# Will this change to a Trainium2 kernel pass its check?

The kernel runs 3 model parts in a row (vith, minicpm2, bitnet) on the 8 cores of one Trainium2 chip. It is written with Tile and Bass and kept as a source tree under src/, which a build step joins into one file. The check builds it, runs it in the instruction-level simulator with the race detector on, and compares the outputs with a reference. The source before the change passes.

## The change

~~~diff
--- a/src/common/norm.py
+++ b/src/common/norm.py
@@ -28,7 +28,7 @@
     nc, tiles, n = k.nc, x.shape[1], x.shape[2]
     sq, xg = (flat(k.sb[f"nm_{kind}_{tag}"], tiles, n) for kind in ("sq", "xg"))
     mean = k.bank(BANK, 128, n)
-    wait(nc.tensor, k.act, x16_at)
+    wait(nc.tensor, k.dve, x16_at)
     v = column_sums(k, mean, x16, range(tiles))
     wait(nc.vector, k.dve, x_at)
     wait(nc.vector, k.pe, v)
--- a/src/common/partial.py
+++ b/src/common/partial.py
@@ -1,6 +1,6 @@
 from src.common.matmul import pipeline
 from src.common.section import wait
-def project(k, part, out, tiles, lhs, rhs, steps, banks, reads):
+def project(k, part, out, tiles, lhs, rhs, steps, banks, reads, every=None):
     nc, w = k.nc, part.width
     view = out.rearrange("p r (t n) -> p r t n", n=w)
     each = min(4, 512 // part.count)
@@ -11,6 +11,6 @@
         wait(engine, k.pe, v)
         dst = view[:, :, cuts[g][0] : cuts[g][-1] + 1, :]
         return line, line.mark(copy(dst, ps.rearrange("p (t r n) -> p r t n", t=len(cuts[g]), n=w)))
-    yield from pipeline(k, groups, banks, take)
+    yield from pipeline(k, groups, banks, take, every)
     k.finish(pe=[*banks, *reads], dve=[*banks, *k.named(out)], act=[*banks, *k.named(out)])
 
--- a/src/common/residual.py
+++ b/src/common/residual.py
@@ -9,14 +9,11 @@
         mm = nc.tensor.matmul(ps, lhsT=k.sb["ident"][:], rhs=rs[:, r, :], start=r == 0, stop=r == CORES - 1)
     v = k.pe.mark(mm)
     wait(nc.vector, k.pe, v)
-    out = x if keep else copy16
-    v = k.dve.mark(nc.vector.scalar_tensor_tensor(out, ps.rearrange("p (t n) -> p t n", n=n), scale, x, op0=ALU.mult, op1=ALU.add))
-    k.finish(pe=[bank, "ident", *k.named(rs)], dve=[bank, *k.named(x, out)])
-    copied = 0
-    if keep and copy16 is not None:
-        wait(nc.scalar, k.dve, v)
-        copied = k.act.mark(nc.scalar.copy(copy16, x))
-        k.finish(act=k.named(x, copy16))
+    x_at = copy_at = 0
+    for out in ([copy16] if copy16 is not None else []) + ([x] if keep else []):
+        v = k.dve.mark(nc.vector.scalar_tensor_tensor(out, ps.rearrange("p (t n) -> p t n", n=n), scale, x, op0=ALU.mult, op1=ALU.add))
+        x_at, copy_at = (v, copy_at) if out is x else (x_at, v)
+    k.finish(pe=[bank, "ident", *k.named(rs)], dve=[bank, *k.named(x, *([copy16] if copy16 is not None else []))])
     yield
-    return v, copied
+    return x_at, copy_at
 
--- a/src/main.py
+++ b/src/main.py
@@ -14,7 +14,7 @@
     nc = tc.nc
     arena = Arena(nc, consts.ENTRIES + vectors.ENTRIES + norm.ENTRIES + vith.ENTRIES + minicpm2.ENTRIES + bitnet.ENTRIES, STAGES)
     k = Kernel(tc, ins, outs, arena)
-    k.dram = {"v_out": nc.dram_tensor("v_out", [512, 1280], BF16), "m_out": nc.dram_tensor("m_out", [512, 1536], BF16)}
+    k.dram = {"v_out": nc.dram_tensor("v_out", [512, 1280], BF16, addr_space="Shared"), "m_out": nc.dram_tensor("m_out", [512, 1536], BF16, addr_space="Shared")}
     receivers = [name for name in arena.sb if name.startswith(RECEIVERS)]
     with tc.manual_schedule(), exchange.opened(k, [*receivers, *k.dram.values()]):
         run(k, Stream(k, vith.LOADS + bitnet.KEYS + minicpm2.LOADS + bitnet.LOADS, STAGES))
--- a/src/minicpm2/mlp.py
+++ b/src/minicpm2/mlp.py
@@ -38,11 +38,11 @@
     k.dve.mark(k.nc.vector.memset(k.sb["m_wo2"][64:128, :], 0.0))
     k.finish(dve=["m_wdown", "m_wo2"])
     yield
-def down(k, part, lo=0, hi=TILES):
+def down(k, part, every=None):
     sb, n = k.sb, part.name
     yield from partial.project(
-        k, part, sb[f"m_part{n}"][:], range(lo, hi),
+        k, part, sb[f"m_part{n}"][:], range(TILES),
         lambda s, m: sb["m_wdown"][:, s, m * 128 : (m + 1) * 128], lambda s: sb[f"m_hid{n}"][:, s, :],
-        HID_TILES, BANKS, ["m_wdown", f"m_hid{n}"],
+        HID_TILES, BANKS, ["m_wdown", f"m_hid{n}"], every,
     )
 
--- a/src/schedule.py
+++ b/src/schedule.py
@@ -45,7 +45,7 @@
     weave(k, "v_down0", v_mlp.down(k, V0), (stream.beside(3), 0, 1))
     v_oproj.share(k, V0)
     weave(k, "v_up1", v_mlp.up(k, V1), (stream.beside(4), 0, 1))
-    weave(k, "v_down1", v_mlp.down(k, V1), (_v0_to_m(k), 0, 1), (stream.beside(2), 0, 1))
+    weave(k, "v_down1", v_mlp.down(k, V1, every=5), (_v0_to_m(k), 0, 1), (stream.beside(2), 0, 1))
     m_norms.share(k, A)
     m_norms.share(k, B)
     v_oproj.share(k, V1)
@@ -66,18 +66,19 @@
     m_norms.share(k, C)
     weave(k, "m_norm2a", m_norms.second(k, A), (m_norms.keep_input(k, C), 2, 1))
     m_norms.share(k, A)
-    weave(k, "m_qkvc", m_qkv.run(k, C), (stream.beside(6), 0, 1))
+    weave(k, "m_qkvc", m_qkv.run(k, C), (v_output.turn(k, V0, (6, 7)), 0, 1), (stream.beside(6), 0, 1))
+    v_output.store(k, V0)
     weave(k, "m_gatea", m_mlp.gate_up(k, A, every=12, lag=1), (m_attention.run(k, C, (0,)), 0, 1))
     weave(k, "m_downa", m_mlp.down(k, A), (m_attention.run(k, C, (1,)), 0, 1))
     m_oproj.share(k, A)
-    weave(k, "m_attnc2", m_attention.run(k, C, (2,)), (v_output.turn(k, V0, (0, 1)), 0, 1))
+    weave(k, "m_attnc2", m_attention.run(k, C, (2,)), (v_output.turn(k, V1, (0, 1)), 0, 1))
+    v_output.store(k, V1)
     k.stage = "m_c"
+    weave(k, "b_first", _a_to_bitnet(k))
+    b_norms.share(k)
     weave(k, "m_oprojc", m_oproj.run(k, C))
     m_oproj.share(k, C)
-    v_output.store(k, V0)
-    weave(k, "b_first", _a_to_bitnet(k))
-    b_norms.share(k)
-    weave(k, "m_attnb0", m_attention.run(k, B, (0, 1)), (v_output.turn(k, V1, (0, 1)), 1, 1), (m_output.turn(k, A, (0, 1)), 4, 1))
+    weave(k, "m_attnb0", m_attention.run(k, B, (0, 1)), (m_output.turn(k, A, (0, 1)), 3, 1))
 def _a_to_bitnet(k):
     yield from m_output.finish(k, A)
     yield from b_norms.first(k, k.dve.count)
@@ -87,7 +88,6 @@
     b_qkv.share(k)
     weave(k, "m_norm2c", m_norms.second(k, C), (b_norms.keep_input(k), 1, 1))
     m_norms.share(k, C)
-    v_output.store(k, V1)
     b_norms.slices(k)
     m_output.store(k, A)
     weave(k, "m_attnb2", m_attention.run(k, B, (2,)), (stream.beside(5), 0, 1))
--- a/src/vith/mlp.py
+++ b/src/vith/mlp.py
@@ -19,11 +19,11 @@
     yield from pipeline(k, groups, banks, take, lag=lag)
     nc.scalar.preload_act_table_set(LN_EXP)
     k.finish(pe=[*banks, "v_wup", f"v_hall{n}"], act=[*banks, "vec", f"v_hid{n}"])
-def down(k, part, lo=0, hi=TILES):
+def down(k, part, every=None):
     sb, n = k.sb, part.name
     yield from partial.project(
-        k, part, sb[f"v_part{n}"][:], range(lo, hi),
+        k, part, sb[f"v_part{n}"][:], range(TILES),
         lambda s, m: sb["v_wdown"][:, s, m * 128 : (m + 1) * 128], lambda s: sb[f"v_hid{n}"][:, s, :],
-        HID_TILES, BANKS, ["v_wdown", f"v_hid{n}"],
+        HID_TILES, BANKS, ["v_wdown", f"v_hid{n}"], every,
     )
 
~~~

## Review

The diff moves the x16 wait in src/common/norm.py from k.act to k.dve, and residual.py now returns two counts of k.dve. This look, from that hunk, asks which functions in norm.py take x_at and x16_at, and what the defaults and the other engines of the norm wait on.

~~~text
$ cat -n src/common/norm.py | sed -n '1,75p'
1	from src.common.hw import ALU, BF16, CORES, F32, FN
2	from src.common.section import wait
3	BANK = 2
4	WIDE = 12 * 32
5	_LIVES = (("v0", "start", "v_mlp"), ("v1", "start", "v_mlp"), ("ma", "v_mlp", "m_ab"), ("mb", "v_mlp", "b_mlp"), ("mc", "m_ab", "b_attn"), ("b", "m_c", "end"))
6	ENTRIES = [
7	    (f"nm_{kind}_{name}", (128, size), dtype, first, last)
8	    for name, first, last in _LIVES
9	    for kind, size, dtype in (("sq", WIDE, BF16), ("xg", WIDE, F32), ("row", 64, F32))
10	]
11	def spread(ap, tiles):
12	    return ap.unsqueeze(1).broadcast_to([ap.shape[0], tiles, ap.shape[1]])
13	def along(ap, n):
14	    return ap.unsqueeze(2).broadcast_to([ap.shape[0], ap.shape[1], n])
15	def flat(buffer, tiles, n):
16	    return buffer[:, 0 : tiles * n].rearrange("p (t n) -> p t n", n=n)
17	def column_sums(k, ps, src, tiles):
18	    for i, t in enumerate(tiles):
19	        mm = k.nc.tensor.matmul(ps, lhsT=k.sb["ones"][:], rhs=src[:, t, :], start=i == 0, stop=i == len(tiles) - 1)
20	    return k.pe.mark(mm)
21	def rstd(k, row, ps, width, after):
22	    act = k.nc.scalar
23	    wait(act, k.pe, after)
24	    v = k.act.mark(act.activation(row, ps, FN.Ln, bias=k.sb["eps"][:], scale=1.0 / width))
25	    wait(act, k.act, v)
26	    return k.act.mark(act.activation(row, row, FN.Exp, scale=-0.5))
27	def center(k, tag, x, x16, gain, x_at=0, x16_at=0):
28	    nc, tiles, n = k.nc, x.shape[1], x.shape[2]
29	    sq, xg = (flat(k.sb[f"nm_{kind}_{tag}"], tiles, n) for kind in ("sq", "xg"))
30	    mean = k.bank(BANK, 128, n)
31	    wait(nc.tensor, k.act, x16_at)
32	    v = column_sums(k, mean, x16, range(tiles))
33	    wait(nc.vector, k.dve, x_at)
34	    wait(nc.vector, k.pe, v)
35	    v = k.dve.mark(nc.vector.scalar_tensor_tensor(xg, spread(mean, tiles), -1.0 / (128 * tiles), x, op0=ALU.mult, op1=ALU.add))
36	    wait(nc.scalar, k.dve, v)
37	    v = k.act.mark(nc.scalar.activation(sq, xg, FN.Square))
38	    wait(nc.vector, k.act, v)
39	    k.dve.mark(nc.vector.tensor_tensor(xg, xg, along(gain, n), op=ALU.mult))
40	    k.finish(pe=[BANK, "ones", *k.named(x16)], dve=[BANK, f"nm_xg_{tag}", *k.named(x, gain)], act=[f"nm_sq_{tag}", f"nm_xg_{tag}"])
41	    yield
42	    return v
43	def runs(tiles_of):
44	    out, first = [], 0
45	    for i in range(1, len(tiles_of) + 1):
46	        if i == len(tiles_of) or tiles_of[i] != tiles_of[i - 1] + 1:
47	            out.append((first, i, tiles_of[first]))
48	            first = i
49	    return out
50	def squares(k, tag, x, gain, tiles_of, x_at=0):
51	    nc, n = k.nc, x.shape[2]
52	    sq = flat(k.sb[f"nm_sq_{tag}"], x.shape[1], n)
53	    xg = flat(k.sb[f"nm_xg_{tag}"], len(tiles_of), n)
54	    wait(nc.scalar, k.dve, x_at)
55	    wait(nc.vector, k.dve, x_at)
56	    squared = k.act.mark(nc.scalar.activation(sq, x, FN.Square))
57	    for first, last, at in runs(tiles_of):
58	        v = k.dve.mark(nc.vector.tensor_tensor(xg[:, first:last, :], x[:, at : at + last - first, :], along(gain[:, first:last], n), op=ALU.mult))
59	    k.finish(act=[f"nm_sq_{tag}", *k.named(x)], dve=[f"nm_xg_{tag}", *k.named(x, gain)])
60	    yield
61	    return squared
62	def scale(k, tag, out, tiles_of, squared, bias=None):
63	    nc, n, tiles = k.nc, out.shape[2], out.shape[1]
64	    have = max(tiles_of) + 1
65	    sq, xg = flat(k.sb[f"nm_sq_{tag}"], have, n), flat(k.sb[f"nm_xg_{tag}"], tiles, n)
66	    row, ps = k.sb[f"nm_row_{tag}"][:, 0:n], k.bank(BANK, 128, n, col0=256)
67	    wait(nc.tensor, k.act, squared)
68	    v = column_sums(k, ps, sq, tiles_of)
69	    v = rstd(k, row, ps, 128 * len(tiles_of), v)
70	    wait(nc.vector, k.act, v)
71	    wait(nc.vector, k.dve, k.dve.count)
72	    if bias is None:
73	        k.dve.mark(nc.vector.tensor_tensor(out, xg, spread(row, tiles), op=ALU.mult))
74	    else:
75	        v = k.dve.mark(nc.vector.tensor_tensor(xg, xg, spread(row, tiles), op=ALU.mult))
~~~

In norm.py center() line 31 waits for x16_at on k.act and line 33 for x_at on k.dve; squares() waits on k.dve for x_at. This look, from those lines and residual.py, asks who calls center, squares and the residual, with which counts, and where the callers' x16 is written.

~~~text
$ grep -rnE 'center\(|squares\(|residual\.|x16_at|x_at|\.first\(|\.second\(|copy16|x16|keep_input|def turn|def store|every' src
src/minicpm2/output.py:7:    yield from residual.add(k, k.sb[f"m_x{n}"][:], k.sb[f"m_rs{n}"][:], norm.BANK, scale=DAMP, copy16=k.sb[f"m_y{n}"][:], keep=False)
src/minicpm2/output.py:8:def turn(k, part, banks):
src/minicpm2/output.py:10:def store(k, part):
src/minicpm2/output.py:11:    exchange.rows_everywhere(k, k.dram["m_out"][:, :], _rows(k, part), (part,))
src/minicpm2/output.py:15:def store_last(k, part):
src/minicpm2/tables.py:17:def turn(k):
src/minicpm2/mlp.py:7:def gate_up(k, part, lo=0, hi=HID_TILES, every=None, lag=0):
src/minicpm2/mlp.py:34:    yield from pipeline(k, groups, BANKS, take, every, lag)
src/minicpm2/norms.py:10:def first(k, part, x_at=0):
src/minicpm2/norms.py:12:    squared = yield from norm.squares(k, tag, _input(k, part), k.sb["vec"][:, column("minicpm2_g_a")], TILE_OF, x_at)
src/minicpm2/norms.py:14:def keep_input(k, part):
src/minicpm2/norms.py:23:    x_at, _ = yield from residual.add(k, x, sb[f"m_rs{n}"][:], norm.BANK, scale=DAMP)
src/minicpm2/norms.py:24:    squared = yield from norm.squares(k, tag, x, sb["vec"][:, column("minicpm2_g_m")], range(12), x_at)
src/schedule.py:18:        weave(k, f"v_first{half.name}", v_norms.first(k, half))
src/schedule.py:38:    weave(k, "v_norm0", v_norms.second(k, V0), (v_oproj.run(k, V1), 0, 1))
src/schedule.py:43:    weave(k, "v_up0", v_norms.second(k, V1), (v_mlp.up(k, V0, banks=(0, 1, 3, 4), lag=3), 0, 1), (stream.beside(6), 0, 1))
src/schedule.py:55:        yield from m_norms.first(k, part, k.dve.count)
src/schedule.py:58:    yield from m_norms.first(k, C, k.dve.count)
src/schedule.py:61:    weave(k, "m_qkva", warm(k, 3, 1, 8), (m_qkv.run(k, A), 0, 1), (m_norms.keep_input(k, A), 0, 1))
src/schedule.py:65:    weave(k, "m_firstc", _v1_to_m(k), (stream.beside(2), 0, 1), (m_norms.keep_input(k, B), 3, 1))
src/schedule.py:67:    weave(k, "m_norm2a", m_norms.second(k, A), (m_norms.keep_input(k, C), 2, 1))
src/schedule.py:70:    weave(k, "m_gatea", m_mlp.gate_up(k, A, every=12, lag=1), (m_attention.run(k, C, (0,)), 0, 1))
src/schedule.py:83:    yield from b_norms.first(k, k.dve.count)
src/schedule.py:88:    weave(k, "m_norm2c", m_norms.second(k, C), (b_norms.keep_input(k), 1, 1))
src/schedule.py:99:    weave(k, "m_gatec0", m_mlp.gate_up(k, C, 0, 2, every=12), (stream.beside(4), 0, 1))
src/schedule.py:102:    weave(k, "m_gatec1", m_mlp.gate_up(k, C, 2, 4, every=12), (stream.beside(4), 0, 1))
src/schedule.py:104:    weave(k, "b_norm2", b_norms.second(k), (m_oproj.run(k, B), 0, 1))
src/schedule.py:110:    weave(k, "m_norm2b", m_norms.second(k, B))
src/schedule.py:117:    weave(k, "m_gateb", m_mlp.gate_up(k, B, every=12), (m_output.finish(k, C), 1, 1))
src/common/norm.py:27:def center(k, tag, x, x16, gain, x_at=0, x16_at=0):
src/common/norm.py:31:    wait(nc.tensor, k.act, x16_at)
src/common/norm.py:32:    v = column_sums(k, mean, x16, range(tiles))
src/common/norm.py:33:    wait(nc.vector, k.dve, x_at)
src/common/norm.py:40:    k.finish(pe=[BANK, "ones", *k.named(x16)], dve=[BANK, f"nm_xg_{tag}", *k.named(x, gain)], act=[f"nm_sq_{tag}", f"nm_xg_{tag}"])
src/common/norm.py:50:def squares(k, tag, x, gain, tiles_of, x_at=0):
src/common/norm.py:54:    wait(nc.scalar, k.dve, x_at)
src/common/norm.py:55:    wait(nc.vector, k.dve, x_at)
src/common/section.py:36:            for stage, first, every in others:
src/common/section.py:37:                if i >= first and (i - first) % every == 0:
src/common/rows.py:2:def turn(k, out, y, banks):
(67 lines in all)
~~~

The printed 40 of 67 lines show minicpm2/norms.py lines 23 and 24 taking x_at from the residual's first value, and no caller of center. This look, from center in the norm.py hunk and the v_norms calls in schedule.py, asks how src/vith/norms.py calls center, the residual and the norms.

~~~text
$ grep -rnE '^|center' src/vith/norms.py
1:from src.common import exchange, norm, residual
2:from src.common.hw import ALU
3:from src.common.vectors import column
4:from src.vith.config import TILES
5:def share(k, part):
6:    exchange.gather(k, k.sb[f"v_hall{part.name}"][:], k.sb[f"v_h{part.name}"][:].rearrange("p t n -> p (t n)"))
7:def first(k, part):
8:    x, tag = k.sb["v_xperm"][:, :, part.slots], f"v{part.name}"
9:    squared = yield from norm.center(k, tag, x, x, k.sb["v_ga"][:])
10:    yield from norm.scale(k, tag, k.sb[f"v_h{part.name}"][:], range(TILES), squared, bias=k.sb["v_ba"][:])
11:def add_bias(k, part, name):
12:    x = k.sb[f"v_x{part.name}"]
13:    bias = norm.along(k.sb["vec"][:, column(name)], part.width)
14:    k.dve.mark(k.nc.vector.tensor_tensor(x[:], x[:], bias, op=ALU.add))
15:    k.finish(dve=[f"v_x{part.name}", "vec"])
16:    yield
17:def second(k, part):
18:    n, sb, tag = part.name, k.sb, f"v{part.name}"
19:    x, x16 = sb[f"v_x{n}"][:], sb[f"v_x16{n}"][:]
20:    x_at, x16_at = yield from residual.add(k, x, sb[f"v_rs{n}"][:], norm.BANK, copy16=x16)
21:    squared = yield from norm.center(k, tag, x, x16, sb["vec"][:, column("vith_g_m")], x_at, x16_at)
22:    yield from norm.scale(k, tag, sb[f"v_h{n}"][:], range(TILES), squared, bias=sb["vec"][:, column("vith_b_m")])
23:    yield from add_bias(k, part, "vith_b_down")
~~~

vith/norms.py lines 20 and 21 pass residual.add's two values to center as x_at and x16_at, so k.dve counts meet line 31. This look, from the schedule.py hunks, asks what order weave, stage and share take before and around the moved turns, stores and b_first.

~~~text
$ cat -n src/schedule.py | sed -n '32,100p'
32	    weave(k, "b_tables", b_tables.build(k))
33	    k.stage = "v_attn"
34	    weave(k, "v_attn0", v_attention.run(k, V0), (stream.beside(6), 0, 1), (warm(k, 0, 6, 3), 0, 1))
35	    weave(k, "v_oproj0", v_oproj.run(k, V0))
36	    v_oproj.share(k, V0)
37	    weave(k, "v_attn1", v_attention.run(k, V1), (stream.beside(2), 0, 1), (warm(k, 0, 6, 3), 0, 1))
38	    weave(k, "v_norm0", v_norms.second(k, V0), (v_oproj.run(k, V1), 0, 1))
39	    v_norms.share(k, V0)
40	    v_oproj.share(k, V1)
41	    weave(k, "b_keys", b_cache.turns(k, [(lo, min(60, lo + 8), 3 + i % 5, i % 2 == 0) for i, lo in enumerate(range(0, 60, 8))]), (m_mlp.clear(k), 4, 1))
42	    k.stage = "v_mlp"
43	    weave(k, "v_up0", v_norms.second(k, V1), (v_mlp.up(k, V0, banks=(0, 1, 3, 4), lag=3), 0, 1), (stream.beside(6), 0, 1))
44	    v_norms.share(k, V1)
45	    weave(k, "v_down0", v_mlp.down(k, V0), (stream.beside(3), 0, 1))
46	    v_oproj.share(k, V0)
47	    weave(k, "v_up1", v_mlp.up(k, V1), (stream.beside(4), 0, 1))
48	    weave(k, "v_down1", v_mlp.down(k, V1), (_v0_to_m(k), 0, 1), (stream.beside(2), 0, 1))
49	    m_norms.share(k, A)
50	    m_norms.share(k, B)
51	    v_oproj.share(k, V1)
52	def _v0_to_m(k):
53	    yield from v_output.finish(k, V0)
54	    for part in (A, B):
55	        yield from m_norms.first(k, part, k.dve.count)
56	def _v1_to_m(k):
57	    yield from v_output.finish(k, V1)
58	    yield from m_norms.first(k, C, k.dve.count)
59	def _minicpm2(k, stream):
60	    k.stage = "m_ab"
61	    weave(k, "m_qkva", warm(k, 3, 1, 8), (m_qkv.run(k, A), 0, 1), (m_norms.keep_input(k, A), 0, 1))
62	    weave(k, "m_attna", m_attention.run(k, A), (m_qkv.run(k, B), 0, 1), (stream.beside(5), 0, 1))
63	    weave(k, "m_oproja", m_oproj.run(k, A))
64	    m_oproj.share(k, A)
65	    weave(k, "m_firstc", _v1_to_m(k), (stream.beside(2), 0, 1), (m_norms.keep_input(k, B), 3, 1))
66	    m_norms.share(k, C)
67	    weave(k, "m_norm2a", m_norms.second(k, A), (m_norms.keep_input(k, C), 2, 1))
68	    m_norms.share(k, A)
69	    weave(k, "m_qkvc", m_qkv.run(k, C), (stream.beside(6), 0, 1))
70	    weave(k, "m_gatea", m_mlp.gate_up(k, A, every=12, lag=1), (m_attention.run(k, C, (0,)), 0, 1))
71	    weave(k, "m_downa", m_mlp.down(k, A), (m_attention.run(k, C, (1,)), 0, 1))
72	    m_oproj.share(k, A)
73	    weave(k, "m_attnc2", m_attention.run(k, C, (2,)), (v_output.turn(k, V0, (0, 1)), 0, 1))
74	    k.stage = "m_c"
75	    weave(k, "m_oprojc", m_oproj.run(k, C))
76	    m_oproj.share(k, C)
77	    v_output.store(k, V0)
78	    weave(k, "b_first", _a_to_bitnet(k))
79	    b_norms.share(k)
80	    weave(k, "m_attnb0", m_attention.run(k, B, (0, 1)), (v_output.turn(k, V1, (0, 1)), 1, 1), (m_output.turn(k, A, (0, 1)), 4, 1))
81	def _a_to_bitnet(k):
82	    yield from m_output.finish(k, A)
83	    yield from b_norms.first(k, k.dve.count)
84	def _bitnet(k, stream):
85	    k.stage = "b_attn"
86	    weave(k, "b_qkv", b_qkv.run(k))
87	    b_qkv.share(k)
88	    weave(k, "m_norm2c", m_norms.second(k, C), (b_norms.keep_input(k), 1, 1))
89	    m_norms.share(k, C)
90	    v_output.store(k, V1)
91	    b_norms.slices(k)
92	    m_output.store(k, A)
93	    weave(k, "m_attnb2", m_attention.run(k, B, (2,)), (stream.beside(5), 0, 1))
94	    weave(k, "b_rope", b_rope.run(k), (warm(k, 3, 3, 2), 0, 1))
95	    weave(k, "b_scores", b_scores.run(k), (warm(k, 3, 3, 2), 0, 1))
96	    weave(k, "b_mix", b_mix.run(k))
97	    b_mix.share(k)
98	    k.stage = "b_oproj"
99	    weave(k, "m_gatec0", m_mlp.gate_up(k, C, 0, 2, every=12), (stream.beside(4), 0, 1))
100	    weave(k, "b_oproj", b_oproj.run(k))
~~~

The earlier grep showed rows.turn, exchange.rows_everywhere and section.py without their bodies. This look, from weave, finish and wait in the schedule and residual hunks, asks what src/common/section.py does at a finish and a wait.

~~~text
$ grep -rnE '^' src/common/section.py
1:from contextlib import contextmanager
2:SETS = 3
3:class Line:
4:    def __init__(self, tc, name):
5:        self.sem, self.count = tc.alloc_semaphore(name), 0
6:    def mark(self, inst):
7:        inst.then_inc(self.sem, 1)
8:        self.count += 1
9:        return self.count
10:def wait(engine, line, count):
11:    if count:
12:        engine.wait_ge(line.sem, count)
13:class Lines:
14:    def __init__(self, tc):
15:        self.sets = [{n: Line(tc, f"{n}{i}") for n in ("pe", "act", "dve", "pool")} for i in range(SETS)]
16:        self.turn = 0
17:    def next(self):
18:        self.turn += 1
19:        lines = self.sets[self.turn % SETS]
20:        for line in lines.values():
21:            line.count = 0
22:        return lines
23:@contextmanager
24:def section(k, name):
25:    lines = k.lines.next()
26:    k.pe, k.act, k.dve, k.pool = (lines[n] for n in ("pe", "act", "dve", "pool"))
27:    k.done = {}
28:    with k.tc.tile_critical(name=name, done=k.done):
29:        yield
30:        for line in lines.values():
31:            if line.count:
32:                k.done.setdefault((line.sem, line.count), [])
33:def weave(k, name, main, *others):
34:    with section(k, name):
35:        for i, _ in enumerate(main):
36:            for stage, first, every in others:
37:                if i >= first and (i - first) % every == 0:
38:                    next(stage, None)
39:        for stage, _, _ in others:
40:            for _ in stage:
(41 lines in all)
~~~

schedule.py shows V0's turn moving from m_attnc2 to m_qkvc and b_first moving ahead of m_oprojc; section.py rotates three sets of counters and fills k.done. Hazards named: WAR on v_x16 slots, same-engine x order, PSUM banks 6 and 7, bank 2 under every=5, row tile lives, store queues, Shared address. Where are the banks, the row tiles and the stores set?

~~~text
$ grep -rnE 'def (finish|bank|named|pipeline|opened|rows_everywhere|transpose)|class (Kernel|Arena)|^\w*BANKS? =|f"v_(x16|x|rs|y)\{|f"m_(y|rs)\{|_rows|STAGES =|"m_out|"v_out|RECEIVERS =' src
src/main.py:10:RECEIVERS = ("v_hall", "v_rs", "m_hall", "m_rs", "b_hall", "b_mine", "b_xs", "b_hidall", "b_outall", "m_rowsall")
src/main.py:17:    k.dram = {"v_out": nc.dram_tensor("v_out", [512, 1280], BF16), "m_out": nc.dram_tensor("m_out", [512, 1536], BF16)}
src/minicpm2/output.py:3:def _rows(k, part):
src/minicpm2/output.py:4:    return k.sb[{"a": "m_rowsa", "b": "rows0", "c": "rows1"}[part.name]][0 : part.width, :]
src/minicpm2/output.py:5:def finish(k, part):
src/minicpm2/output.py:7:    yield from residual.add(k, k.sb[f"m_x{n}"][:], k.sb[f"m_rs{n}"][:], norm.BANK, scale=DAMP, copy16=k.sb[f"m_y{n}"][:], keep=False)
src/minicpm2/output.py:9:    yield from rows.turn(k, _rows(k, part), k.sb[f"m_y{part.name}"][:], banks)
src/minicpm2/output.py:11:    exchange.rows_everywhere(k, k.dram["m_out"][:, :], _rows(k, part), (part,))
src/minicpm2/output.py:14:    k.nc.sync.dma_start(k.outs[1][rows, :], k.dram["m_out"][rows, :])
src/minicpm2/output.py:16:    exchange.gather(k, k.sb["m_rowsall"][:], _rows(k, part))
src/minicpm2/output.py:17:    k.nc.sync.dma_start(k.outs[1][part.cols, :].rearrange("(r n) f -> n r f", n=part.width), k.sb["m_rowsall"][:])
src/minicpm2/mlp.py:6:BANKS = (0, 1)
src/minicpm2/plan.py:32:    ("m_rowsall", (20, CORES, WIDTH), BF16, "tail", "end"),
src/minicpm2/plan.py:33:    ("m_rowsa", (12, WIDTH), BF16, "m_c", "end"),
src/minicpm2/plan.py:54:        (f"m_rs{_n}", (128, CORES, TILES * _w), BF16, {"a": "v_mlp", "b": "b_attn", "c": "m_ab"}[_n], _out),
src/minicpm2/plan.py:56:        (f"m_y{_n}", (128, TILES, _w), BF16, _out, "end"),
src/minicpm2/norms.py:7:    return k.sb[f"v_y{half.name}"][:, :, slots]
src/minicpm2/norms.py:23:    x_at, _ = yield from residual.add(k, x, sb[f"m_rs{n}"][:], norm.BANK, scale=DAMP)
src/minicpm2/oproj.py:3:BANKS = (0, 1)
src/minicpm2/oproj.py:13:    exchange.swap(k, k.sb[f"m_rs{part.name}"][:], k.sb[f"m_part{part.name}"][:])
src/schedule.py:8:STAGES = ["start", "v_qkv", "v_attn", "v_mlp", "m_ab", "m_c", "b_attn", "b_oproj", "b_mlp", "tail", "end"]
src/schedule.py:118:    weave(k, "m_rowsc", m_output.turn(k, C, (6, 7)))
src/schedule.py:126:    weave(k, "m_rowsb", m_output.turn(k, B, (6, 7)))
src/common/norm.py:3:BANK = 2
src/common/arena.py:35:class Arena:
src/common/vectors.py:10:ENTRIES = [("vec_rows", (128, 128), BF16, "start", "start"), ("vec", (128, TOTAL), F32, "start", "end")]
src/common/vectors.py:19:    rows, sp, landed = k.sb["vec_rows"], k.nc.sync, k.tc.alloc_semaphore("vectors")
src/common/vectors.py:26:    k.dve.mark(k.nc.vector.memset(k.sb["vec_rows"][:], 0.0))
src/common/vectors.py:27:    k.finish(dve=["vec_rows"])
src/common/vectors.py:31:    v = k.pe.mark(k.nc.tensor.transpose(ps, k.sb["vec_rows"][0:TOTAL, :], k.sb["ident"][0:TOTAL, 0:TOTAL]))
src/common/vectors.py:34:    k.finish(pe=[bank, "vec_rows", "ident"], dve=[bank, "vec"])
src/common/attention.py:5:def banks(units):
src/common/matmul.py:2:def pipeline(k, groups, banks, take, every=None, lag=0):
src/common/exchange.py:5:def opened(k, receivers):
src/common/exchange.py:18:def rows_everywhere(k, out, rows, parts):
src/common/kernel.py:3:class Kernel:
src/common/kernel.py:9:    def bank(self, i, rows, cols, row0=0, col0=0):
src/common/kernel.py:11:    def bank16(self, i, rows, cols, row0=0, col0=0):
src/common/kernel.py:14:    def finish(self, **used):
src/common/kernel.py:20:    def named(self, *aps):
(69 lines in all)
~~~

minicpm2/output.py line 4 names rows0 and rows1 next to m_rowsa, which starts at m_c; kernel.py lines 3 to 20 hold bank, finish and named. This look, from exchange in main.py's hunk, asks what receivers and semaphores rows_everywhere and opened use.

~~~text
$ cat -n src/common/exchange.py | sed -n '1,60p'
1	from contextlib import contextmanager
2	from src.common.hw import CORES, GROUP
3	SEMS = 48
4	@contextmanager
5	def opened(k, receivers):
6	    outs = [(k.sb[r] if isinstance(r, str) else r)[:] for r in receivers]
7	    with k.tc.collective(replica_groups=GROUP, shared_outs=outs, sems=SEMS) as k.cc:
8	        k.slots = iter(k.cc.sems)
9	        yield
10	def _move(k, out, calls, how):
11	    got = next(k.slots)
12	    n = sum(k.cc.remote_dma_broadcast_einops(dst, src, remote_sem=got, **{how: pattern}) for dst, src, pattern in calls)
13	    k.cc.wait_inc(got, n, acquire=[out])
14	def gather(k, out, mine):
15	    _move(k, out, [(out, mine, "R p f -> S p R f")], "repeat")
16	def swap(k, out, parts):
17	    _move(k, out, [(out, parts, "R p S f -> S p R f")], "rearrange")
18	def rows_everywhere(k, out, rows, parts):
19	    calls, at = [], 0
20	    for part in parts:
21	        calls.append((out[part.cols, :], rows[at : at + part.width, :], "R p f -> S (R p) f"))
22	        at += part.width
23	    _move(k, out, calls, "repeat")
24	def sequences_to_owner(k, mine, qkv, q_cols):
25	    q_end = CORES * q_cols
26	    q = mine[:, 0:q_end].rearrange("a (r f) -> a r f", r=CORES)
27	    kv = mine[:, q_end:].rearrange("a (c r f) -> a c r f", c=2, r=CORES)
28	    _move(k, mine, [
29	        (q, qkv[:, 0:q_cols], "R (S a) f -> S a R f"),
30	        (kv, qkv[:, q_cols:].rearrange("n (c f) -> n c f", c=2), "R (S a) c f -> S a c R f"),
31	    ], "rearrange")
32	def rows_to_owner(k, mine, cols):
33	    _move(k, mine, [(mine.rearrange("a (r f) -> a r f", r=CORES), cols, "R (S a) f -> S a R f")], "rearrange")
34	def columns_to_owner(k, mine, rows):
35	    _move(k, mine, [(mine, rows, "R a (S f) -> S (R a) f")], "rearrange")
~~~

The looks so far gave v_y and v_x16 as uses without their entries, and rows0 and rows1 without their stages. This look, from the turn and store hunks and the x16 tile, asks the stages and sizes of those tiles, the banks of qkv and attention, and the kernel's finish.

~~~text
$ grep -rnE '"rows[01]"|rows\{|v_x16|v_y|^BANKS|BANKS =|banks=|, banks\)|k\.bank16|k\.bank\(|self\.done|k\.named|tile_release|self\.stage|def banks|return \(|list\(range' src
src/minicpm2/output.py:4:    return k.sb[{"a": "m_rowsa", "b": "rows0", "c": "rows1"}[part.name]][0 : part.width, :]
src/minicpm2/output.py:8:def turn(k, part, banks):
src/minicpm2/output.py:9:    yield from rows.turn(k, _rows(k, part), k.sb[f"m_y{part.name}"][:], banks)
src/minicpm2/tables.py:24:        ps = k.bank16(c, 128, 512)
src/minicpm2/mlp.py:6:BANKS = (0, 1)
src/minicpm2/plan.py:34:    ("rows0", (32, WIDTH), BF16, "m_ab", "end"),
src/minicpm2/plan.py:35:    ("rows1", (32, WIDTH), BF16, "m_ab", "end"),
src/minicpm2/attention.py:7:    return (sb["m_q01"] if j == 1 else sb["m_kq"])[64:128, :], sb["m_k2"][64:128, :]
src/minicpm2/attention.py:19:        ps = k.bank(bank, DIM, part.count, row0=row)
src/minicpm2/qkv.py:7:    ps = k.bank(bank, rows, part.count)
src/minicpm2/qkv.py:20:    ps = k.bank(bank, 128, n)
src/minicpm2/qkv.py:31:    ps = k.bank16(bank, rows, len(tiles) * DIM)
src/minicpm2/qkv.py:55:    ps = k.bank(1, 128, part.count)
src/minicpm2/norms.py:7:    return k.sb[f"v_y{half.name}"][:, :, slots]
src/minicpm2/norms.py:18:    k.finish(act=k.named(x[:], y))
src/minicpm2/oproj.py:3:BANKS = (0, 1)
src/schedule.py:43:    weave(k, "v_up0", v_norms.second(k, V1), (v_mlp.up(k, V0, banks=(0, 1, 3, 4), lag=3), 0, 1), (stream.beside(6), 0, 1))
src/common/norm.py:30:    mean = k.bank(BANK, 128, n)
src/common/norm.py:40:    k.finish(pe=[BANK, "ones", *k.named(x16)], dve=[BANK, f"nm_xg_{tag}", *k.named(x, gain)], act=[f"nm_sq_{tag}", f"nm_xg_{tag}"])
src/common/norm.py:59:    k.finish(act=[f"nm_sq_{tag}", *k.named(x)], dve=[f"nm_xg_{tag}", *k.named(x, gain)])
src/common/norm.py:66:    row, ps = k.sb[f"nm_row_{tag}"][:, 0:n], k.bank(BANK, 128, n, col0=256)
src/common/norm.py:78:    k.finish(pe=[BANK, "ones", f"nm_sq_{tag}"], act=[BANK, "eps", f"nm_row_{tag}"], dve=[f"nm_row_{tag}", f"nm_xg_{tag}", *k.named(out, *([bias] if bias is not None else []))])
src/common/partial.py:15:    k.finish(pe=[*banks, *reads], dve=[*banks, *k.named(out)], act=[*banks, *k.named(out)])
src/common/stream.py:5:        self.name, self.src, self.stage, self.view, self.cut = name, src, stage, view, cut
src/common/stream.py:17:        self.k, self.stages = k, stages
src/common/stream.py:23:        assert self.stages.index(load.stage) <= self.stages.index(k.stage), f"{load.name} is not due in {k.stage}"
src/common/rows.py:2:def turn(k, out, y, banks):
src/common/rows.py:6:        ps = k.bank16(b, n, w * 128)
src/common/rows.py:13:        k.finish(pe=["ident", b, *k.named(y)], **{name: [b, *k.named(out)]})
src/common/vectors.py:30:    ps = k.bank16(bank, 128, TOTAL)
src/common/attention.py:3:S_BANKS, T_BANKS = (3, 4, 5), (6, 7)
src/common/attention.py:5:def banks(units):
src/common/attention.py:6:    return (*S_BANKS[: len(units)], *T_BANKS[: len(units)])
src/common/attention.py:20:        scored[u] = k.pe.mark(unit.score(k.bank(S_BANKS[u % 3], unit.rows, unit.keys)))
src/common/attention.py:23:        ps = k.bank(S_BANKS[u % 3], unit.rows, unit.keys)
src/common/attention.py:40:        ps = k.bank16(T_BANKS[u % 2], 128, len(unit.starts) * unit.rows)
src/common/attention.py:46:        src = k.bank16(T_BANKS[u % 2], 128, len(unit.starts) * unit.rows).rearrange("p (c n) -> p c n", n=unit.rows)
src/common/matmul.py:12:        ps = k.bank(bank, rows, cols * len(products))
src/common/matmul.py:28:            mm = k.nc.tensor.matmul(k.bank(bank, 128, 512), lhsT=k.sb["ident"][:], rhs=k.sb["filler"][:], start=True, stop=True)
src/common/residual.py:7:    ps = k.bank(bank, 128, size)
(72 lines in all)
~~~

norm.py lines 3, 30 and 31 put mean in bank 2 behind x16_at, and vith/norms.py line 20 gives residual.add that same bank; qkv.py's banks 6 and 7 are still open. This look, from k.bank in residual.py line 7, asks whether ps and mean share bytes in PSUM and what finish and named do.

~~~text
$ cat -n src/common/kernel.py | sed -n '1,35p'
1	from src.common.hw import BF16
2	from src.common.section import Lines
3	class Kernel:
4	    def __init__(self, tc, ins, outs, arena):
5	        self.tc, self.nc, self.ins, self.outs = tc, tc.nc, ins, outs
6	        self.sb, self.banks = arena, arena.banks
7	        self.lines = Lines(tc)
8	        self.dram = {}
9	    def bank(self, i, rows, cols, row0=0, col0=0):
10	        return self.banks[i][row0 : row0 + rows, col0 : col0 + cols]
11	    def bank16(self, i, rows, cols, row0=0, col0=0):
12	        view = self.banks[i][row0 : row0 + rows, :].bitcast(BF16)
13	        return view[:, col0 : col0 + cols]
14	    def finish(self, **used):
15	        for name, things in used.items():
16	            line = getattr(self, name)
17	            assert line.count, name
18	            listed = self.done.setdefault((line.sem, line.count), [])
19	            listed.extend((self.banks[t] if isinstance(t, int) else self.sb[t])[:] for t in things)
20	    def named(self, *aps):
21	        return [self.sb.name_of[ap.tensor.name] for ap in aps]
~~~

rows.py and matmul.py were shown by single lines, and matmul.py line 12 opens a bank. This look, from the every argument that the partial.py hunk hands to pipeline, asks what one step of pipeline emits between two norm steps and whether its PE instructions wait on k.dve.

~~~text
$ cat -n src/common/matmul.py | sed -n '1,32p'
1	from src.common.section import wait
2	def pipeline(k, groups, banks, take, every=None, lag=0):
3	    assert lag < len(banks)
4	    pe, free, filled, issued = k.nc.tensor, {}, [], 0
5	    def evacuate():
6	        g, ps, count = filled.pop(0)
7	        free[banks[g % len(banks)]] = take(g, ps, count)
8	    for g, (rows, cols, products) in enumerate(groups):
9	        bank = banks[g % len(banks)]
10	        if bank in free:
11	            wait(pe, *free[bank])
12	        ps = k.bank(bank, rows, cols * len(products))
13	        for i, steps in enumerate(products):
14	            for s, (lhsT, rhs) in enumerate(steps):
15	                mm = pe.matmul(ps[:, i * cols : (i + 1) * cols], lhsT=lhsT, rhs=rhs, start=s == 0, stop=s == len(steps) - 1)
16	                issued += 1
17	                if every and issued % every == 0 and (s < len(steps) - 1 or i < len(products) - 1):
18	                    yield
19	        filled.append((g, ps, k.pe.mark(mm)))
20	        if len(filled) > lag:
21	            evacuate()
22	        yield
23	    while filled:
24	        evacuate()
25	def warm(k, bank, steps, count):
26	    for step in range(steps):
27	        for _ in range(count):
28	            mm = k.nc.tensor.matmul(k.bank(bank, 128, 512), lhsT=k.sb["ident"][:], rhs=k.sb["filler"][:], start=True, stop=True)
29	        k.pe.mark(mm)
30	        if step == steps - 1:
31	            k.finish(pe=[bank, "ident", "filler"])
32	        yield
~~~

main.py line 17 gives v_out and m_out no address space, and exchange.py line 7 passes them as shared_outs. This look, from the addr_space argument in the main.py hunk, asks whether anything refuses Shared for a collective's output.

~~~text
$ grep -rnE 'addr_space|Shared' lib/concourse
(library or docs, not printed)
~~~

qkv.py lines 7, 20, 31 and 55 open banks whose numbers the printed lines hold for line 55 alone, bank 1. This look, from the V0 turn on banks 6 and 7 woven into m_qkvc, asks which banks m_qkv.run passes and whether 6 or 7 is among them.

~~~text
$ cat -n src/minicpm2/qkv.py | sed -n '1,80p'
1	from src.common.hw import ALU
2	from src.common.section import wait
3	from src.minicpm2.config import DIM, PART_TILES, TILES, TILE_SIZES, TILE_STARTS
4	OUT = ("m_q01", "m_kq")
5	def _product(k, part, bank, rows, lo):
6	    h = k.sb[f"m_hall{part.name}"][:].rearrange("p r (t n) -> p r t n", n=part.width)
7	    ps = k.bank(bank, rows, part.count)
8	    for t in range(TILES):
9	        mm = k.nc.tensor.matmul(ps, lhsT=k.sb["m_wqkv"][:, t, lo : lo + rows], rhs=h[:, :, t, :], start=t == 0, stop=t == TILES - 1)
10	    return ps, k.pe.mark(mm)
11	def _first_term(k, part, i, ps, v):
12	    nc, sb, n = k.nc, k.sb, part.count
13	    wait(nc.scalar, k.pe, v)
14	    raw = k.act.mark(nc.scalar.copy(sb["m_raw"][:, i, 0:n], ps))
15	    wait(nc.vector, k.act, raw)
16	    t1 = k.dve.mark(nc.vector.scalar_tensor_tensor(sb["m_t1"][:, i, 0:n], ps, sb["m_scale"][:, i : i + 1], sb["m_cos"][:, part.cols], op0=ALU.mult, op1=ALU.mult))
17	    return raw, t1
18	def _cross_term(k, part, i, bank, raw):
19	    nc, sb, n = k.nc, k.sb, part.count
20	    ps = k.bank(bank, 128, n)
21	    wait(nc.tensor, k.act, raw)
22	    v = k.pe.mark(nc.tensor.matmul(ps, lhsT=sb["m_turn"][:], rhs=sb["m_raw"][:, i, 0:n], start=True, stop=True))
23	    wait(nc.vector, k.pe, v)
24	    v = k.dve.mark(nc.vector.scalar_tensor_tensor(sb["m_t2"][:, i, 0:n], ps, sb["m_scale"][:, i : i + 1], sb["m_sin"][:, part.cols], op0=ALU.mult, op1=ALU.mult))
25	    wait(nc.vector, k.dve, v)
26	    return k.dve.mark(nc.vector.tensor_tensor(sb[OUT[i]][:, part.cols], sb["m_t1"][:, i, 0:n], sb["m_t2"][:, i, 0:n], op=ALU.add))
27	def _turn_values(k, part, bank, copied):
28	    nc, sb = k.nc, k.sb
29	    tiles = PART_TILES[part.name]
30	    rows = TILE_SIZES[tiles[0]]
31	    ps = k.bank16(bank, rows, len(tiles) * DIM)
32	    wait(nc.tensor, k.act, copied)
33	    for i, c in enumerate(tiles):
34	        tr = nc.tensor.transpose(ps[:, i * DIM : (i + 1) * DIM], sb["m_vt"][:, TILE_STARTS[c] : TILE_STARTS[c] + rows], sb["ident"][0:DIM, 0:DIM])
35	    wait(nc.vector, k.pe, k.pe.mark(tr))
36	    k.dve.mark(nc.vector.tensor_copy(sb["m_v"][0:rows, tiles[0] : tiles[-1] + 1, :], ps.rearrange("p (c d) -> p c d", d=DIM)))
37	def run(k, part):
38	    nc, sb = k.nc, k.sb
39	    ps1, v = _product(k, part, 0, 128, 128)
40	    raw1, cos1 = _first_term(k, part, 1, ps1, v)
41	    yield
42	    ps0, v = _product(k, part, 1, 128, 0)
43	    raw0, cos0 = _first_term(k, part, 0, ps0, v)
44	    yield
45	    wait(nc.tensor, k.dve, cos1)
46	    turned1 = _cross_term(k, part, 1, 0, raw1)
47	    wait(nc.tensor, k.dve, cos0)
48	    psv, v = _product(k, part, 1, DIM, 256)
49	    wait(nc.scalar, k.pe, v)
50	    copied = k.act.mark(nc.scalar.copy(sb["m_vt"][:, part.cols], psv))
51	    yield
52	    wait(nc.tensor, k.dve, turned1)
53	    turned0 = _cross_term(k, part, 0, 0, raw0)
54	    wait(nc.tensor, k.act, copied)
55	    ps = k.bank(1, 128, part.count)
56	    v = k.pe.mark(nc.tensor.matmul(ps, lhsT=sb["swap"][0:64, :], rhs=sb["m_kq"][0:64, part.cols], start=True, stop=True))
57	    wait(nc.scalar, k.pe, v)
58	    k.act.mark(nc.scalar.copy(sb["m_k2"][64:128, part.cols], ps[64:128, :]))
59	    yield
60	    wait(nc.tensor, k.dve, turned0)
61	    _turn_values(k, part, 0, copied)
62	    k.finish(
63	        pe=[0, 1, f"m_hall{part.name}", "m_wqkv", "m_turn", "m_raw", "m_kq", "m_vt", "swap", "ident"],
64	        act=[0, 1, "m_raw", "m_vt", "m_k2"],
65	        dve=[0, 1, "m_t1", "m_t2", "m_q01", "m_kq", "m_v", "m_cos", "m_sin", "m_scale"],
66	    )
67	    yield
~~~

Whether Shared is refused stays open. qkv.py uses banks 0 and 1, so banks 6 and 7 stay free there. kernel.py line 10 slices bank 2 from column 0 for both ps and mean, and matmul.py line 11 adds no wait in pipeline's first group, where free is empty. Does the check report the bank 2 overwrite?

## Verdict

1. With copy16 and keep set, residual.py now makes two DVE operations that both read ps: copy16 first, then x. It returns their separate counts. center waits on k.dve for x16_at.
2. Before, the single DVE read of ps came before the ACT copy, and PE waited for that copy at norm.py line 31. So ps was read before mean was written.
3. Now line 31 waits for the first DVE operation. vith/norms.py line 20 gives residual.add norm.BANK, 2 (norm.py line 3). kernel.py line 10 starts ps and mean (norm.py line 30) at row 0, column 0 of bank 2, so column_sums overwrites columns the second operation still reads. The x_at wait on line 33 holds DVE, not PE.
4. In v_up0, the v_mlp.up step between them is pipeline's first group: free is empty, so matmul.py line 11 adds no wait. finish (kernel.py lines 14 to 19) records buffers in k.done and emits no wait itself. This should fire as a race between PE's write and DVE's read; v_norm0 likely has it too.
5. m_qkvc: qkv.py lines 39 to 61 use banks 0 and 1, apart from the V0 turn's 6 and 7. rows0 and rows1 start at m_ab (plan.py lines 34 and 35), but V0's row tile was not read: open.
6. Open, weighed lower: Shared v_out and m_out, the moved stores and b_first, every=5 beside bank 2, and DVE's x read followed by its x write without a wait.

Forecast: data race.

## The check

~~~text
tile_stack_vith_minicpm2_bitnet.py: 50 modules, 1653 lines
E   concourse.bass_interp.WorkerRaceCondition: Worker process crashed during simulation: 1 (exit code 1), 2 (exit code 1), 3 (exit code 1), 4 (exit code 1), 5 (exit code 1), 6 (exit code 1), 7 (exit code 1)
E   Worker 1 raised bass_rust.PsumBankConflict: PSUM bank conflict (core 0): DVE READ(bank2) and the earlier PE WRITE(bank2) both use PSUM bank 2, partitions 0-31, and nothing orders them: the earlier instruction is PE instruction #337 and engine DVE is only synchronized with PE instructions through #325. Two engines may not access one 2048-byte PSUM bank within the same 32-partition quadrant at the same time, reads included and whether or not their bytes overlap (here partitions 0-127 on PE and 0-127 on DVE): the bank is one single-ported RAM per partition and the hardware does not arbitrate. On trn2 the NEFF runs to completion and NRT reports TRAINIUM_NC_ERROR_TYPE_PSUM_COLLISION (NRT_EXEC_COMPLETED_WITH_ERR, code 1004), a colliding read can return corrupted data and a colliding Activation or DVE write is mostly dropped; measured for every pairing of a PE write, an Activation read or write and a DVE read or write in one block, clean across quadrants and across banks. Order the two with a semaphore wait, or put them on different banks. (neuron-cc's scheduler fences such pairs, in a 
E   Prior Instruction I-1052 :  PE Matmult out=[dt.float32@bank2_set:[[512, 128], [1, 32]]] in=[dt.bfloat16@timed_kernel/v_x160_140_set+224:[[320, 128], [1, 32]], dt.bfloat16@timed_kernel/ones_97_set:[[128, 128], [1, 128]]] start_tensor_calc=False stop_tensor_calc=False tile_size=(128, 128) tile_position=(0, 0)  layer=timed_kernel
E   Current Instruction I-1037 : DVE TensorScalarPtr out=[dt.float32@timed_kernel/v_x0_138_set:[[320, 128], [1, 320]]] in=[dt.float32@bank2_set:[[512, 128], [1, 320]], 1, dt.float32@timed_kernel/v_x0_138_set:[[320, 128], [1, 320]]] op0=AluOpType.mult reverse0=False op1=AluOpType.add reverse1=False apply_transpose=False is_tensor_scalar_addr=False is_scalar_tensor_tensor=True is_tensor_tensor_scan=False negate_second_output=False  update:S[dve1]++1 layer=timed_kernel
E   Prior WRITE AP: PhysicalAccessPattern(ap=[[512, 128], [1, 32]], offset=0, dtype=dt.float32, dynamic_ap_info=None, memref='bank2', memsetref='bank2_set', shape_register=None, bass_ap=None)
E   Current READ AP: PhysicalAccessPattern(ap=[[512, 128], [1, 320]], offset=0, dtype=dt.float32, dynamic_ap_info=None, memref='bank2', memsetref='bank2_set', shape_register=None, bass_ap=None)
E   Prior Instruction Traceback:
E     File "test_sim_stack_vith_minicpm2_bitnet.py", line 1161, in test_tile_stack_vith_minicpm2_bitnet
E       _rtest()
E     File "test_sim_stack_vith_minicpm2_bitnet.py", line 867, in test_tile_stack_vith_minicpm2_bitnet
E       _ret = tile_stack_vith_minicpm2_bitnet_kernel(tc, ins, outs)
E     File "src/main.py:20, in tile_stack_vith_minicpm2_bitnet_kernel
E       schedule__run(k, common_stream__Stream(k, vith_plan__LOADS + bitnet_plan__KEYS + minicpm2_plan__LOADS + bitnet_plan__LOADS, schedule__STAGES))
E     File "src/schedule.py:131, in schedule__run
E       schedule___vith(k, stream)
E     File "src/schedule.py:38, in schedule___vith
E       common_section__weave(k, "v_norm0", vith_norms__second(k, common_parts__V0), (vith_oproj__run(k, common_parts__V1), 0, 1))
E     File "src/common/section.py:35, in common_section__weave
E       for i, _ in enumerate(main):
E     File "src/vith/norms.py:21, in vith_norms__second
E       squared = yield from common_norm__center(k, tag, x, x16, sb["vec"][:, common_vectors__column("vith_g_m")], x_at, x16_at)
E     File "src/common/norm.py:32, in common_norm__center
E       v = common_norm__column_sums(k, mean, x16, range(tiles))
E     File "src/common/norm.py:19, in common_norm__column_sums
E       mm = k.nc.tensor.matmul(ps, lhsT=k.sb["ones"][:], rhs=src[:, t, :], start=i == 0, stop=i == len(tiles) - 1)
E   Current Instruction Traceback:
E     File "test_sim_stack_vith_minicpm2_bitnet.py", line 1161, in test_tile_stack_vith_minicpm2_bitnet
E       _rtest()
E     File "test_sim_stack_vith_minicpm2_bitnet.py", line 867, in test_tile_stack_vith_minicpm2_bitnet
E       _ret = tile_stack_vith_minicpm2_bitnet_kernel(tc, ins, outs)
E     File "src/main.py:20, in tile_stack_vith_minicpm2_bitnet_kernel
E       schedule__run(k, common_stream__Stream(k, vith_plan__LOADS + bitnet_plan__KEYS + minicpm2_plan__LOADS + bitnet_plan__LOADS, schedule__STAGES))
E     File "src/schedule.py:131, in schedule__run
E       schedule___vith(k, stream)
E     File "src/schedule.py:38, in schedule___vith
E       common_section__weave(k, "v_norm0", vith_norms__second(k, common_parts__V0), (vith_oproj__run(k, common_parts__V1), 0, 1))
E     File "src/common/section.py:35, in common_section__weave
E       for i, _ in enumerate(main):
E     File "src/vith/norms.py:20, in vith_norms__second
E       x_at, x16_at = yield from common_residual__add(k, x, sb[f"v_rs{n}"][:], common_norm__BANK, copy16=x16)
E     File "src/common/residual.py:14, in common_residual__add
E       v = k.dve.mark(nc.vector.scalar_tensor_tensor(out, ps.rearrange("p (t n) -> p t n", n=n), scale, x, op0=common_hw__ALU.mult, op1=common_hw__ALU.add))
E   (The other workers' errors are in this exception's `raised`, and on stderr.)
1 failed
~~~

## Finding the cause

The check confirmed the bank 2 race: the PE Matmult of norm.py line 32 writes what residual.py line 14 still reads on DVE, in v_norm0. This look, from v_oproj.run in that weave, asks which banks vith's oproj, mlp and attention use, so that a bank for the residual can be found.

~~~text
$ grep -rnE 'BANKS|bank' src/vith
src/vith/output.py:9:def turn(k, part, banks):
src/vith/output.py:10:    yield from rows.turn(k, _rows(k, part), k.sb[f"v_y{part.name}"][:], banks)
src/vith/mlp.py:7:BANKS = (0, 1)
src/vith/mlp.py:8:def up(k, part, lo=0, hi=HID_TILES, banks=BANKS, lag=0):
src/vith/mlp.py:19:    yield from pipeline(k, groups, banks, take, lag=lag)
src/vith/mlp.py:21:    k.finish(pe=[*banks, "v_wup", f"v_hall{n}"], act=[*banks, "vec", f"v_hid{n}"])
src/vith/mlp.py:27:        HID_TILES, BANKS, ["v_wdown", f"v_hid{n}"], every,
src/vith/attention.py:11:        def go(bank):
src/vith/attention.py:12:            ps = k.bank(bank, DIM, part.count)
src/vith/attention.py:24:    banks, names = attention.banks(units), [f"v_pt{part.name}", "v_p", "v_stat"]
src/vith/attention.py:25:    k.finish(pe=[*banks, *names, "v_q", "v_k", "v_v", "ident"], act=[*banks, *names], dve=[*banks, *names, f"v_mix{part.name}"])
src/vith/embed.py:14:def _turn(k, bank, tile):
src/vith/embed.py:15:    ps = k.bank16(bank, 128, TILES * OWN)
src/vith/qkv.py:22:    turned = k.bank16(2, 128, 2 * HEADS * DIM)
src/vith/oproj.py:3:BANKS = (0, 1)
src/vith/oproj.py:9:        HEADS, BANKS, ["v_wo", f"v_mix{n}"],
~~~

The sections v_norm0 and v_up0 run the residual and center together; whether the residual's own bank clashes depends on its matmuls and its finish. This look, from residual.py line 14 in the traceback, asks how ps is sized, which engine fills it and which bank its finish lists.

~~~text
$ cat -n src/common/residual.py | sed -n '1,20p'
1	from src.common.hw import ALU, CORES
2	from src.common.section import wait
3	def add(k, x, rs, bank, scale=1.0, copy16=None, keep=True):
4	    nc, tiles, n = k.nc, x.shape[1], x.shape[2]
5	    size = tiles * n
6	    assert size <= 512, "one bank"
7	    ps = k.bank(bank, 128, size)
8	    for r in range(CORES):
9	        mm = nc.tensor.matmul(ps, lhsT=k.sb["ident"][:], rhs=rs[:, r, :], start=r == 0, stop=r == CORES - 1)
10	    v = k.pe.mark(mm)
11	    wait(nc.vector, k.pe, v)
12	    x_at = copy_at = 0
13	    for out in ([copy16] if copy16 is not None else []) + ([x] if keep else []):
14	        v = k.dve.mark(nc.vector.scalar_tensor_tensor(out, ps.rearrange("p (t n) -> p t n", n=n), scale, x, op0=ALU.mult, op1=ALU.add))
15	        x_at, copy_at = (v, copy_at) if out is x else (x_at, v)
16	    k.finish(pe=[bank, "ident", *k.named(rs)], dve=[bank, *k.named(x, *([copy16] if copy16 is not None else []))])
17	    yield
18	    return x_at, copy_at
~~~

stream.beside is woven into v_up0 next to center and the residual, and the earlier grep showed stream.py lines 5, 17 and 23 without the body of beside. This look, from stream.beside(6) in schedule.py line 43, asks whether a stream step touches a PSUM bank or the k.dve counter.

~~~text
$ cat -n src/common/stream.py | sed -n '1,50p'
1	from src.common.section import section
2	RING = 4
3	class Load:
4	    def __init__(self, name, src, stage, view=lambda t: t[:], cut=1):
5	        self.name, self.src, self.stage, self.view, self.cut = name, src, stage, view, cut
6	    def pieces(self):
7	        return [(self, i) for i in range(self.cut)]
8	    def operands(self, k, i):
9	        dst, src = self.view(k.sb[self.name]), self.src(k)
10	        if self.cut == 1:
11	            return dst, src
12	        n = dst.shape[1]
13	        lo, hi = i * n // self.cut, (i + 1) * n // self.cut
14	        return dst[:, lo:hi], src[:, lo:hi]
15	class Stream:
16	    def __init__(self, k, loads, stages):
17	        self.k, self.stages = k, stages
18	        self.queue = [piece for load in loads for piece in load.pieces()]
19	        self.issued, self.counts = 0, {}
20	        self.ring = [k.tc.alloc_semaphore(f"load{i}") for i in range(RING)]
21	    def _issue(self):
22	        k, (load, i) = self.k, self.queue.pop(0)
23	        assert self.stages.index(load.stage) <= self.stages.index(k.stage), f"{load.name} is not due in {k.stage}"
24	        if self.counts.get("section") is not k.done:
25	            self.counts = {"section": k.done}
26	        slot = self.issued % RING
27	        sem, before = self.ring[slot], self.counts.get(slot, 0)
28	        if before:
29	            k.nc.sync.wait_ge(sem, before)
30	        dst, src = load.operands(k, i)
31	        k.nc.sync.dma_start(dst, src).then_inc(sem, 16)
32	        self.counts[slot] = before + 16
33	        k.done.setdefault((sem, before + 16), []).append(k.sb[load.name][:])
34	        self.issued += 1
35	    def now(self, count):
36	        for _ in range(count):
37	            with section(self.k, f"load_{self.issued}"):
38	                self._issue()
39	    def beside(self, count):
40	        k = self.k
41	        for _ in range(count):
42	            if k.pe.count:
43	                k.nc.sync.wait_ge(k.pe.sem, k.pe.count)
44	            self._issue()
45	            yield
~~~

vith's oproj uses banks 0 and 1, schedule.py line 43 gives v_mlp.up banks 0, 1, 3 and 4, and the printed stream lines touch no PSUM; residual.py lists its bank from its argument. This patch gives the residual.add call in second() of vith/norms.py bank 5. Does the check then pass, or does another part of the change fail?

PsumBankConflict on bank 2 in v_norm0: the DVE operation of residual.py line 14 that writes v_x0 reads 320 columns of bank 2, while the PE Matmult of norm.py line 19, called from line 32, writes 32 columns of the same bank. Events: DVE writes v_x16 first and counts up; PE passes norm.py line 31, which now waits on k.dve for that first count, and writes mean; DVE has still to read ps for x. Before the change PE waited for the ACT copy, which itself waited for the one DVE read. The new line 31 together with the copy-first loop at residual.py line 13 set it off, because vith/norms.py line 20 passes residual.add norm.BANK, the bank that center takes for mean at norm.py line 30. Bank 5 for the residual's sum lets PE start while x is written.

~~~diff
--- a/src/vith/norms.py
+++ b/src/vith/norms.py
@@ -2,6 +2,7 @@
 from src.common.hw import ALU
 from src.common.vectors import column
 from src.vith.config import TILES
+SUM_BANK = 5
 def share(k, part):
     exchange.gather(k, k.sb[f"v_hall{part.name}"][:], k.sb[f"v_h{part.name}"][:].rearrange("p t n -> p (t n)"))
 def first(k, part):
@@ -17,7 +18,7 @@
 def second(k, part):
     n, sb, tag = part.name, k.sb, f"v{part.name}"
     x, x16 = sb[f"v_x{n}"][:], sb[f"v_x16{n}"][:]
-    x_at, x16_at = yield from residual.add(k, x, sb[f"v_rs{n}"][:], norm.BANK, copy16=x16)
+    x_at, x16_at = yield from residual.add(k, x, sb[f"v_rs{n}"][:], SUM_BANK, copy16=x16)
     squared = yield from norm.center(k, tag, x, x16, sb["vec"][:, column("vith_g_m")], x_at, x16_at)
     yield from norm.scale(k, tag, sb[f"v_h{n}"][:], range(TILES), squared, bias=sb["vec"][:, column("vith_b_m")])
     yield from add_bias(k, part, "vith_b_down")
~~~

The bank 2 conflict should disappear, since ps lies in bank 5 and mean in bank 2, and v_oproj.run and v_mlp.up leave bank 5 alone in v_norm0 and v_up0. The check likely passes; the Shared DRAM tensors and the moved stores have not been run to their end.

~~~text
tile_stack_vith_minicpm2_bitnet.py: 50 modules, 1654 lines
Relative error of output 0 in the simulator: 3.357e-03
Relative error of output 1 in the simulator: 3.805e-03
Relative error of output 2 in the simulator: 6.495e-03
1 passed
~~~

The fix was run again with one part left out at a time (lines of the changed kernel):
- src/vith/norms.py:5: needed; without it: E   NameError: name 'SUM_BANK' is not defined
- src/vith/norms.py:20: needed; without it: E   concourse.bass_interp.WorkerRaceCondition: Worker process crashed during simulation: 2 (exit code 1), 5 (exit code 1), 6 (exit code 1), 7 (exit code 1), 8 (exit code 1)

## Why

In second() of vith/norms.py copy16 and keep are both set, so line 14 of the changed residual.py runs twice on DVE: it writes v_x16, then v_x, and both operations read ps in bank 2. norm.py line 31 now holds PE for the first count on k.dve, so column_sums writes mean into bank 2 with nothing ordering it against the second read. The check stopped in v_norm0 with PsumBankConflict, naming that Matmult and the DVE operation writing v_x0. With the sum in bank 5 the check passed; without that line it ended in WorkerRaceCondition again. No run restored the old wait alone.

In second(), PE's write of mean failed behind the first of two DVE reads of its bank; it held behind the ACT copy that followed a single read, and with ps in another bank.

Read before the verdict: src/common/norm.py:1-75, src/schedule.py:32-100, src/common/exchange.py:1-60, src/common/kernel.py:1-35, src/common/matmul.py:1-32, src/minicpm2/qkv.py:1-80.
